# Will this change to a Trainium2 kernel pass its check?

The kernel runs 3 model parts in a row (stable3, qwenmoe, mobilellm) on the 8 cores of one Trainium2 chip. It is written with Tile and Bass and kept as a source tree under src/, which a build step joins into one file. The check builds it, runs it in the instruction-level simulator with the race detector on, and compares the outputs with a reference. The source before the change passes.

## The change

~~~diff
--- a/src/qwenmoe/config.py
+++ b/src/qwenmoe/config.py
@@ -1,11 +1,13 @@
 from src.common.stream import Load
 D, F = 2048, 352
 EXPERTS = 4
-J = 4
+J = 2
 TILES = 16
+CHUNKS = TILES // J
 HID = [128, 128, 96]
 GATE, UP = (0, 2), (1, 3)
 HALVES = 2
+STEP = CHUNKS // HALVES
 A = [(0, 384), (384, 384), (768, 384)]
 B = [(1152, 448), (1600, 448)]
 DOWN_A, DOWN_B = (4, 5, 6), (5, 6)
@@ -17,16 +19,18 @@
         for name in ("gate", "up"):
             w = matrix(ins, name, e).rearrange("(c p j) n -> p c (j n)", p=128, j=J)
             for h in range(HALVES):
-                src = w[:, 2 * h:2 * h + 2]
-                out.append(Load(f"qw_{name}{e}{h}", [128, 2, J * F], lambda t, src=src: [(t[:], src)]))
+                src = w[:, STEP * h:STEP * h + STEP]
+                out.append(Load(f"qw_{name}{e}{h}", [128, STEP, J * F], lambda t, src=src: [(t[:], src)]))
     return out
 def loads_down(ins, part, cols):
     first, end = cols[0][0], cols[-1][0] + cols[-1][1]
+    cut = {"a": 640, "b": 512}[part]
     out = []
     for e in range(EXPERTS):
         w = matrix(ins, "down", e)[:, first:end]
         main, tail = w[0:256].rearrange("(k p) n -> p k n", p=128), w[256:352]
-        out.append(Load(f"qw_down_{part}{e}", [128, 3, end - first],
-                        lambda t, main=main, tail=tail: [(t[:, 0:2, :], main), (t[:96, 2, :], tail)]))
+        def pieces(t, main=main, tail=tail):
+            return [(dst[..., a:b], src[..., a:b]) for a, b in ((0, cut), (cut, end - first)) for dst, src in ((t[:, 0:2, :], main), (t[:96, 2, :], tail))]
+        out.append(Load(f"qw_down_{part}{e}", [128, 3, end - first], pieces))
     return out
 
--- a/src/qwenmoe/experts.py
+++ b/src/qwenmoe/experts.py
@@ -1,5 +1,5 @@
 from src.common.kit import ACT, ALU
-from src.qwenmoe.config import EXPERTS, F, GATE, HALVES, HID, J, UP
+from src.qwenmoe.config import CHUNKS, F, GATE, HALVES, HID, J, STEP, UP
 def matmuls(kit, e, free):
     nc, mem, stream = kit.nc, kit.mem, kit.stream
     ht = mem["ht2"][:].rearrange("p r (k u t) -> p k u r t", k=16, u=2)
@@ -10,13 +10,13 @@
         for h in range(HALVES):
             load = f"qw_{name}{e}{h}"
             w = stream.wait(nc.tensor, load)
-            for c in (2 * h, 2 * h + 1):
+            for c in range(STEP * h, STEP * h + STEP):
                 for j in range(J):
                     for m, rows in enumerate(HID):
                         at = F * j + 128 * m
-                        mm = nc.tensor.matmul(mem.bank[bank][:rows, 96 * m:96 * m + 96], lhsT=w[:, c % 2, at:at + rows],
+                        mm = nc.tensor.matmul(mem.bank[bank][:rows, 96 * m:96 * m + 96], lhsT=w[:, c % STEP, at:at + rows],
                                               rhs=ht[:, J * c + j], start=c == 0 and j == 0 and m == 0,
-                                              stop=c == 3 and j == J - 1, skip_group_check=True)
+                                              stop=c == CHUNKS - 1 and j == J - 1, skip_group_check=True)
                         began = began or kit.lines["pe"].inc(mm)
             stream.free(mm, load)
         free = []
--- a/src/qwenmoe/head.py
+++ b/src/qwenmoe/head.py
@@ -32,8 +32,8 @@
         flipped = []
         for half, b in enumerate(FLIP):
             ps = mem.bank[b][:].bitcast(BF16)
-            for j in (2 * half, 2 * half + 1):
-                op = nc.tensor.transpose(ps[:, 128 * (j % 2):128 * (j % 2) + 128], h[:, j:512:4], kit.c16["ident"])
+            for j in range(2):
+                op = nc.tensor.transpose(ps[:, 128 * j:128 * j + 128], h[:, 256 * half + j:256 * half + 256:2], kit.c16["ident"])
             flipped.append(pe.inc(op))
         ends = []
         for half, (eng, line, copy) in enumerate(((nc.vector, dve, nc.vector.tensor_copy), (nc.scalar, act, nc.scalar.copy))):
--- a/src/schedule.py
+++ b/src/schedule.py
@@ -30,7 +30,7 @@
         second_layer(kit, mem, x)
         third_layer(kit, mem, x)
 def first_layer(kit, mem, x):
-    stable3.run(kit, "qw_gate11")
+    stable3.run(kit, "qw_up31")
     x.at("y0 parts").rows_to_owners((mem["got1"], mem["part1"]))
 def second_layer(kit, mem, x):
     vectors.spread(kit)
--- a/src/stable3/config.py
+++ b/src/stable3/config.py
@@ -18,7 +18,7 @@
     wd = ins["stable3_w_down"]
     for d in range(3):
         src = wd[256 * d:256 * d + 256, 0:MAIN].rearrange("(k p) n -> p k n", p=128)
-        out.append(Load(f"st_down{d}", [128, PER_LOAD, MAIN], lambda t, src=src: [(t[:], src)]))
-    out.append(Load("st_down3", [96, 1, MAIN], lambda t: [(t[:, 0, :], wd[768:864, 0:MAIN])]))
+        out.append(Load(f"st_down{d}", [128, PER_LOAD, MAIN], lambda t, src=src: [(t[..., a:a + 1024], src[..., a:a + 1024]) for a in (0, 1024)]))
+    out.append(Load("st_down3", [96, 1, MAIN], lambda t: [(t[:, 0, a:a + 1024], wd[768:864, a:a + 1024]) for a in (0, 1024)]))
     return out
 
~~~

## Review

The change alters the row split of the gate and up weights, the pieces of the down loads, the transposes in head.py and the name passed to stable3.run. The config files import Load from src/common/stream.py. How does the stream place a load, issue its pieces, count its semaphore and reuse its slot?

~~~text
$ cat -n src/common/stream.py | sed -n '1,70p'
1	from dataclasses import dataclass, field
2	from src.common.arena import RING, size_of
3	from src.common.kit import BF16
4	from src.common.lines import Line
5	SEMS = 16
6	@dataclass
7	class Load:
8	    name: str
9	    shape: list
10	    pieces: object
11	    tensor: object = None
12	    ready: int = 0
13	    line: object = None
14	    after: int = -1
15	    dmas: list = field(default_factory=list)
16	class Stream:
17	    def __init__(self, kit, loads):
18	        self.kit, self.loads, self.issued, self.released = kit, loads, 0, 0
19	        self.by_name = {ld.name: ld for ld in loads}
20	        self.lines = [Line(kit.tc, f"load{i}") for i in range(SEMS)]
21	        for line in self.lines:
22	            kit.lines[line.name] = line
23	        self.freed = kit.lines["freed"] = Line(kit.tc, "freed")
24	        self.plan()
25	    def plan(self):
26	        at, spans, counts = 0, [], [0] * SEMS
27	        for i, ld in enumerate(self.loads):
28	            n = size_of(ld.shape, BF16)
29	            if at + n > RING:
30	                at = 0
31	            ld.tensor = self.kit.mem.put(f"w{i}", ld.shape, BF16, self.kit.mem.ring_at + at)
32	            over = [k for k, (a, b) in enumerate(spans) if a < at + n and at < b]
33	            ld.after = max([i - SEMS] + over)
34	            spans.append((at, at + n))
35	            at += n
36	            ld.line, ld.dmas = self.lines[i % SEMS], ld.pieces(ld.tensor)
37	            counts[i % SEMS] += 16 * len(ld.dmas)
38	            ld.ready = counts[i % SEMS]
39	        for i in range(1, len(self.loads)):
40	            self.loads[i].after = max(self.loads[i].after, self.loads[i - 1].after)
41	    def issue(self, upto, hold=None):
42	        sync = self.kit.nc.sync
43	        if hold:
44	            hold[0].wait(sync, hold[1])
45	        last = self.loads.index(self.by_name[upto])
46	        while self.issued <= last:
47	            ld = self.loads[self.issued]
48	            if ld.after >= 0:
49	                self.freed.wait(sync, ld.after + 1)
50	            for dst, src in ld.dmas:
51	                count = ld.line.inc(sync.dma_start(out=dst, in_=src), 16)
52	            assert count == ld.ready
53	            self.issued += 1
54	    def wait(self, engine, name):
55	        ld = self.by_name[name]
56	        ld.line.wait(engine, ld.ready)
57	        return ld.tensor
58	    def free(self, inst, name):
59	        assert self.loads[self.released].name == name, (name, self.loads[self.released].name)
60	        self.released += 1
61	        self.freed.inc(inst)
62	    def count_of(self, name):
63	        return self.loads.index(self.by_name[name]) + 1
64	    def begin(self):
65	        self.first = self.released, self.issued
66	    def ends(self, sec):
67	        for i in range(self.first[0], self.released):
68	            sec.ends(self.freed, i + 1, self.loads[i].tensor)
69	        for ld in self.loads[max(self.released, self.first[1]):self.issued]:
70	            sec.ends(ld.line, ld.ready, ld.tensor)
~~~

The change alters the transposes of src/qwenmoe/head.py. Which tile do the transposes read, and where and in which index order are their results copied?

~~~text
$ cat -n src/qwenmoe/head.py | sed -n '1,50p'
1	from src.common.kit import ACT, ALU, BF16
2	from src.common.lines import section
3	FOLD, SUM, FLIP = (0, 1), 2, (3, 4)
4	def run(kit):
5	    nc, mem, lines = kit.nc, kit.mem, kit.lines
6	    pe, act, dve, pool = (lines[n] for n in ("pe", "act", "dve", "pool"))
7	    st, y0, h = mem["stat"], mem["y0"], mem["h2"]
8	    with section(kit, "qw_head") as sec:
9	        folded = []
10	        for half, b in enumerate(FOLD):
11	            for n in range(4):
12	                at = 512 * n + 256 * half
13	                mm = nc.tensor.matmul(mem.bank[b][32 * n:32 * n + 32, 0:256], lhsT=kit.c16["fold12"][:96, :], rhs=mem["got1"][:, at:at + 256],
14	                                      start=True, stop=True, tile_position=(0, 32 * n))
15	            folded.append(pe.inc(mm))
16	        pe.wait(nc.vector, folded[0])
17	        left = dve.inc(nc.vector.tensor_copy(out=y0[:, 0:256], in_=mem.bank[FOLD[0]][:, 0:256]))
18	        pe.wait(nc.scalar, folded[1])
19	        right = act.inc(nc.scalar.copy(out=y0[:, 256:512], in_=mem.bank[FOLD[1]][:, 0:256]))
20	        dve.wait(nc.scalar, left)
21	        act.wait(nc.scalar, right)
22	        squares = act.inc(nc.scalar.activation(out=mem["sq2"][:], in_=y0[:], func=ACT.Square, accum_out=st[:, 40:41]))
23	        act.wait(nc.tensor, squares)
24	        summed = pe.inc(nc.tensor.matmul(mem.bank[SUM][:, 0:1], lhsT=kit.c32["same32"], rhs=st[:, 40:41], start=True, stop=True))
25	        pe.wait(nc.vector, summed)
26	        var = dve.inc(nc.vector.tensor_scalar(out=st[:, 41:42], in0=mem.bank[SUM][:, 0:1], scalar1=1.0 / 2048, scalar2=1e-6, op0=ALU.mult, op1=ALU.add))
27	        dve.wait(nc.gpsimd, var)
28	        rstd = pool.inc(nc.gpsimd.tensor_tensor(out=st[:, 42:43], in0=st[:, 41:42], in1=mem["minus_half"][:, 0:1], op=ALU.pow))
29	        pool.wait(nc.vector, rstd)
30	        normed = dve.inc(nc.vector.scalar_tensor_tensor(out=h[:], in0=y0[:], scalar=st[:, 42:43], in1=mem["gain2"][:], op0=ALU.mult, op1=ALU.mult))
31	        dve.wait(nc.tensor, normed)
32	        flipped = []
33	        for half, b in enumerate(FLIP):
34	            ps = mem.bank[b][:].bitcast(BF16)
35	            for j in (2 * half, 2 * half + 1):
36	                op = nc.tensor.transpose(ps[:, 128 * (j % 2):128 * (j % 2) + 128], h[:, j:512:4], kit.c16["ident"])
37	            flipped.append(pe.inc(op))
38	        ends = []
39	        for half, (eng, line, copy) in enumerate(((nc.vector, dve, nc.vector.tensor_copy), (nc.scalar, act, nc.scalar.copy))):
40	            pe.wait(eng, flipped[half])
41	            dst = mem["h2t"][:].rearrange("p (n j) t -> p j n t", n=4)[:, 2 * half:2 * half + 2]
42	            src = mem.bank[FLIP[half]][:].bitcast(BF16)[:, 0:256].rearrange("p (j n t) -> p j n t", j=2, n=4)[:, :, :, 0:12]
43	            for j in range(2):
44	                op = copy(out=dst[:, j], in_=src[:, j])
45	            ends.append((line, line.inc(op)))
46	        for line, count in ends:
47	            for name in ("got1", "sq2", "stat", "y0", "h2", "h2t", "tab16", "tab32", "gain2", "minus_half"):
48	                sec.ends(line, count, mem[name])
49	            for b in (*FOLD, SUM, *FLIP):
50	                sec.ends(line, count, mem.bank[b])
~~~

In src/schedule.py the change alters the name given to stable3.run. What is the order of the layers and which loads does the stream take?

~~~text
$ cat -n src/schedule.py | sed -n '1,64p'
1	from concourse.engine_type import EngineType
2	from src.common import consts, outputs, vectors
3	from src.common.arena import Arena
4	from src.common.exchange import Exchange, row_pieces
5	from src.common.kit import Kit
6	from src.common.lines import Line
7	from src.common.stream import Stream
8	from src.mobilellm import attend, finish, keys, mlp, out, project
9	from src.mobilellm import config as mobilellm_config
10	from src.mobilellm.config import MINE
11	from src.qwenmoe import config as qwenmoe_config
12	from src.qwenmoe import head
13	from src.qwenmoe import layer as qwenmoe
14	from src.stable3 import config as stable3_config
15	from src.stable3 import layer as stable3
16	from src.stable3 import rest as stable3_rest
17	def loads(ins):
18	    b = qwenmoe_config.loads_down(ins, "b", qwenmoe_config.B)
19	    return (stable3_config.loads(ins) + qwenmoe_config.loads_in(ins) + qwenmoe_config.loads_down(ins, "a", qwenmoe_config.A)
20	            + mobilellm_config.loads_project(ins) + mobilellm_config.loads_past(ins, "k") + mobilellm_config.loads_past(ins, "v")
21	            + b[:2] + mobilellm_config.loads_out(ins) + b[2:] + mobilellm_config.loads_mlp(ins) + stable3_rest.loads(ins))
22	def run(tc, ins, outs):
23	    kit = Kit(tc, ins, outs)
24	    mem = kit.mem = Arena(kit.nc)
25	    kit.lines = {name: Line(tc, name) for name in ("xin", "tab", "vin", "small", "place", "pe", "act", "dve", "pool")}
26	    with mem.stack, tc.manual_schedule(engines={EngineType.Pool, EngineType.SP}), Exchange(kit) as x:
27	        kit.stream = Stream(kit, loads(ins))
28	        consts.embed(kit)
29	        first_layer(kit, mem, x)
30	        second_layer(kit, mem, x)
31	        third_layer(kit, mem, x)
32	def first_layer(kit, mem, x):
33	    stable3.run(kit, "qw_gate11")
34	    x.at("y0 parts").rows_to_owners((mem["got1"], mem["part1"]))
35	def second_layer(kit, mem, x):
36	    vectors.spread(kit)
37	    head.run(kit)
38	    x.at("h2").slots_to_all(mem["ht2"], mem["h2t"])
39	    qwenmoe.run(kit, "mo_k")
40	    x.at("y1 parts").features_to_owners(mem["gotf"], mem["part_a"], MINE)
41	def third_layer(kit, mem, x):
42	    nc, outs = kit.nc, kit.outs
43	    project.run(kit, "qw_down_b1")
44	    x.at("qkv parts").sequences_to_owners(mem["gq"], mem["pq"])
45	    x.at("y0 rows").to_rank0(row_pieces(mem["out0"], mem["y0"], 4, 512))
46	    keys.run(kit)
47	    attend.run(kit, "mo_up")
48	    x.at("mix").slots_to_all(mem["mt_all"], mem["mt"])
49	    qwenmoe.rest_begin(kit)
50	    out.run(kit, "mo_down")
51	    x.at("h4").mine_to_all(mem["h4a"], mem["h4b"], mem["pay"], mem["ss_row"], mem["ss_all"])
52	    qwenmoe.rest_end(kit)
53	    mlp.run(kit, "st_rest")
54	    x.at("mlp parts").features_to_owners(mem["got4"], mem["part4"], MINE)
55	    stable3_rest.run(kit)
56	    x.at("row parts").rows_to_owners((mem["got_a"], mem["part_a"]), (mem["got_o"], mem["part_o"]))
57	    finish.run(kit)
58	    x.at("y2 rows").to_rank0([(lambda r: mem["out2"][:, MINE * r:MINE * r + MINE], mem["y2"][:])])
59	    nc.sync.dma_start(out=outs[2][:, :], in_=mem["out2"][:])
60	    outputs.rows(kit)
61	    x.at("rest rows").to_rank0(row_pieces(mem["out1"], mem["y1a"], 3, 384) + row_pieces(mem["out1"], mem["y1b"], 2, 448, 1152)
62	                               + row_pieces(mem["out0"], mem["y0r"], 1, 512, 2048))
63	    nc.sync.dma_start(out=outs[0][:, :], in_=mem["out0"][:])
64	    nc.sync.dma_start(out=outs[1][:, :], in_=mem["out1"][:])
~~~

What does stable3.run in src/stable3/layer.py do with the load name that the change moves from qw_gate11 to qw_up31?

~~~text
$ cat -n src/stable3/layer.py | sed -n '1,35p'
1	from src.common import vectors
2	from src.common.consts import WIDTH
3	from src.common.lines import section
4	from src.stable3 import down, gate_up, norm
5	def run(kit, upto):
6	    nc, mem, lines = kit.nc, kit.mem, kit.lines
7	    with section(kit, "stable3") as sec:
8	        kit.x_ready = lines["xin"].inc(nc.sync.dma_start(out=mem["x_all"][:], in_=kit.ins["stable3_x"][:, :]), 16)
9	        lines["tab"].inc(nc.sync.dma_start(out=mem["tab32"][:], in_=kit.table[:, 0:WIDTH]), 16)
10	        for i, name in enumerate(("stable3_g_m", "stable3_b_m")):
11	            src = kit.ins[name].rearrange("(c f) -> c f", c=5)
12	            lines["vin"].inc(nc.scalar.dma_start(out=mem["vec_in"][5 * i:5 * i + 5, :], in_=src), 16)
13	        pool = lines["pool"]
14	        pool.wait(nc.gpsimd, pool.inc(nc.gpsimd.memset(mem["minus_half"][:], -0.5)))
15	        kit.stream.issue("st_down3")
16	        std = norm.stats(kit)
17	        vectors.load(kit)
18	        for name in ("out0", "out1", "out2"):
19	            sec.ends(pool, pool.inc(nc.gpsimd.memset(mem[name][:], 0.0)), mem[name])
20	        vec = norm.gains(kit)
21	        ready = norm.flip(kit, std, vec)
22	        up_done = gate_up.matmuls(kit, ready)
23	        down.seed(kit)
24	        hid = gate_up.hidden(kit, up_done)
25	        done = down.matmuls(kit, hid)
26	        down.store(kit, done)
27	        kit.stream.issue(upto)
28	        for line in (lines["act"], lines["dve"]):
29	            for name in ("x_all", "stat", "z1", "ht1", "silu1", "hid1", "part1", "tab16", "tab32", "vec_in", "vec1f", "minus_half"):
30	                sec.ends(line, line.total, mem[name])
31	            for b in range(8):
32	                sec.ends(line, line.total, mem.bank[b])
33	        for name in ("rows", "gates_in"):
34	            sec.ends(lines["small"], lines["small"].total, mem[name])
35	        sec.ends(lines["place"], 16, mem["place32"])
~~~

In stable3/layer.py line 27 run issues loads up to the given name on the sync queue, and stream.py line 49 makes sync wait on freed first when the load's after is at least 0. Schedule line 34 puts the exchange after it. Which ring size and addresses does the arena give?

~~~text
$ cat -n src/common/arena.py | sed -n '1,57p'
1	from contextlib import ExitStack
2	from src.common.consts import WIDTH
3	from src.common.kit import BF16, F32
4	FIXED = {
5	    "tab32": ([128, WIDTH], F32), "tab16": ([128, WIDTH], BF16), "place": ([128, 4, 96], BF16), "minus_half": ([128, 12], F32),
6	    "stat": ([128, 64], F32), "x_all": ([96, 2560], BF16), "vec_in": ([10, 512], BF16), "rows": ([4, 864], BF16), "gates_in": ([96, 3], BF16), "vec1f": ([128, 2, 20], F32),
7	    "hid1": ([128, 7, 96], BF16), "y0": ([128, 512], BF16), "gain2": ([128, 512], BF16), "gates": ([128, 3, 96], F32),
8	    "hid2": ([128, 12, 96], BF16), "part_a": ([96, 1152], BF16), "part_o": ([96, 1408], BF16),
9	    "got_a": ([96, 1152], BF16), "got_o": ([96, 1408], BF16), "y1a": ([96, 384], BF16), "y1b": ([64, 448], BF16), "y0r": ([32, 512], BF16),
10	    "xt": ([128, 2, 48], BF16), "xg": ([128, 2, 48], BF16), "sq3": ([128, 2, 48], F32), "ga": ([128, 2], F32), "turn": ([128, 128], BF16),
11	    "gm": ([128, 2], F32), "qk": ([128, 384], BF16), "v_new": ([32, 384], BF16), "qt": ([128, 3, 4, 6], BF16),
12	    "p": ([108, 193], F32), "pb": ([108, 193], BF16), "pt": ([96, 2, 108], BF16), "dg": ([108, 108], BF16), "pn": ([6, 108], BF16),
13	    "mt": ([128, 9, 6], BF16), "mt_all": ([128, 8, 54], BF16), "x2": ([128, 2, 48], F32), "sq4": ([128, 2, 48], F32), "pay": ([128, 2, 48], BF16),
14	    "ss_row": ([1, 48], F32), "ss_all": ([8, 48], F32), "h4a": ([128, 8, 48], BF16), "h4b": ([128, 48], BF16), "rdiag": ([48, 48], F32),
15	    "r4": ([128, 48], F32), "gate4": ([128, 144], F32), "up4": ([128, 144], F32), "silu4": ([128, 144], F32), "hid4": ([128, 3, 48], BF16),
16	    "part4": ([48, 1152], BF16), "got4": ([48, 8, 144], BF16), "y2": ([48, 144], BF16), "out2": ([48, 1152], BF16),
17	    "got1": ([96, 2048], BF16), "ht2": ([128, 8, 192], BF16), "gotf": ([48, 8, 144], BF16), "gq": ([48, 1922], BF16),
18	    "out0": ([96, 2560], BF16), "out1": ([96, 2048], BF16),
19	}
20	ZONES = {
21	    "low": {
22	        "z1": (0, [96, 2560], BF16), "ht1": (5120, [128, 20, 96], BF16), "silu1": (8960, [128, 672], F32), "part1": (11648, [96, 2048], BF16),
23	        "kt": (0, [128, 18, 194], BF16), "sparse": (7008, [128, 18 * 134], BF16), "pq": (11840, [48, 1922], BF16), 
24	    },
25	    "high": {
26	        "h2": (0, [128, 512], BF16), "h2t": (1024, [128, 16, 12], BF16), "turn_parts": (1408, [128, 2, 128], F32), "sq2": (2432, [128, 512], F32),
27	        "place32": (4480, [128, 4, 96], F32),
28	        "silu2": (0, [128, 2, 288], F32), "tmp2": (2304, [128, 288], F32),
29	    },
30	}
31	RING = 112 * 1024
32	def size_of(shape, dtype):
33	    n = 4 if dtype == F32 else 2
34	    for d in shape[1:]:
35	        n *= d
36	    return -(-n // 32) * 32
37	class Arena:
38	    def __init__(self, nc):
39	        self.nc, self.stack, self.t = nc, ExitStack(), {}
40	        self.start = -(-nc.sbuf_base // 32) * 32
41	        at = 0
42	        for name, (shape, dtype) in FIXED.items():
43	            self.put(name, shape, dtype, at)
44	            at += size_of(shape, dtype)
45	        for uses in ZONES.values():
46	            for name, (offset, shape, dtype) in uses.items():
47	                self.put(name, shape, dtype, at + offset)
48	            at += max(offset + size_of(shape, dtype) for offset, shape, dtype in uses.values())
49	        self.ring_at = at
50	        self.total = at + RING
51	        self.fence = self.stack.enter_context(nc.sbuf_tensor("arena", [128, self.total // 2], BF16))
52	        self.bank = [self.stack.enter_context(nc.psum_tensor(f"bank{i}", [128, 512], F32)) for i in range(8)]
53	    def put(self, name, shape, dtype, at):
54	        self.t[name] = self.nc.alloc_sbuf_tensor_at(name, shape, dtype, offset=self.start + at)
55	        return self.t[name]
56	    def __getitem__(self, name):
57	        return self.t[name]
~~~

stream.py lines 32 and 33 derive the wait of a load from the loads it overlaps in the ring and from i - SEMS. Which shapes and order do the stable3 loads have?

~~~text
$ cat -n src/stable3/config.py | sed -n '1,23p'
1	from src.common.stream import Load
2	D, F = 2560, 864
3	CHUNKS, J = 5, 4
4	TILES = CHUNKS * J
5	HID = [128] * 6 + [96]
6	GATE, UP = (0, 1), (2, 3)
7	FLIP = (4, 5, 6, 7)
8	VEC = 0
9	DOWN = (4, 5, 6, 7)
10	MAIN = 2048
11	PER_LOAD = 2
12	def loads(ins):
13	    out = []
14	    for c in range(CHUNKS):
15	        for name in ("gate", "up"):
16	            w = ins[f"stable3_w_{name}"].rearrange("(c p j) n -> c p (j n)", p=128, j=J)[c]
17	            out.append(Load(f"st_{name}{c}", [128, J * F], lambda t, w=w: [(t[:], w)]))
18	    wd = ins["stable3_w_down"]
19	    for d in range(3):
20	        src = wd[256 * d:256 * d + 256, 0:MAIN].rearrange("(k p) n -> p k n", p=128)
21	        out.append(Load(f"st_down{d}", [128, PER_LOAD, MAIN], lambda t, src=src: [(t[:], src)]))
22	    out.append(Load("st_down3", [96, 1, MAIN], lambda t: [(t[:, 0, :], wd[768:864, 0:MAIN])]))
23	    return out
~~~

The list of loads in schedule.py lines 19 to 21 continues with the qwenmoe loads. In which order do they stand and what were the pieces before the change?

~~~text
$ cat -n src/qwenmoe/config.py | sed -n '1,31p'
1	from src.common.stream import Load
2	D, F = 2048, 352
3	EXPERTS = 4
4	J = 4
5	TILES = 16
6	HID = [128, 128, 96]
7	GATE, UP = (0, 2), (1, 3)
8	HALVES = 2
9	A = [(0, 384), (384, 384), (768, 384)]
10	B = [(1152, 448), (1600, 448)]
11	DOWN_A, DOWN_B = (4, 5, 6), (5, 6)
12	def matrix(ins, name, e):
13	    return ins[f"qwenmoe_w_{name}"][e] if e < 3 else ins[f"qwenmoe_w_s{name[0]}"]
14	def loads_in(ins):
15	    out = []
16	    for e in range(EXPERTS):
17	        for name in ("gate", "up"):
18	            w = matrix(ins, name, e).rearrange("(c p j) n -> p c (j n)", p=128, j=J)
19	            for h in range(HALVES):
20	                src = w[:, 2 * h:2 * h + 2]
21	                out.append(Load(f"qw_{name}{e}{h}", [128, 2, J * F], lambda t, src=src: [(t[:], src)]))
22	    return out
23	def loads_down(ins, part, cols):
24	    first, end = cols[0][0], cols[-1][0] + cols[-1][1]
25	    out = []
26	    for e in range(EXPERTS):
27	        w = matrix(ins, "down", e)[:, first:end]
28	        main, tail = w[0:256].rearrange("(k p) n -> p k n", p=128), w[256:352]
29	        out.append(Load(f"qw_down_{part}{e}", [128, 3, end - first],
30	                        lambda t, main=main, tail=tail: [(t[:, 0:2, :], main), (t[:96, 2, :], tail)]))
31	    return out
~~~

With RING 114688 bytes, loads 0 to 13 end at 10*6912+3*8192+4096=97792, and loads 14 to 16 end at 97792+3*5632=114688. Loads 17 to 29 restart at 0 and end at 13*5632=73216, with indexes 16 apart on one line, so each has after at most 13: no freed wait on a qwenmoe load. The change alters the loop of experts.py over chunks. How do the matmuls wait, index ht and release the loads?

~~~text
$ cat -n src/qwenmoe/experts.py | sed -n '1,51p'
1	from src.common.kit import ACT, ALU
2	from src.qwenmoe.config import EXPERTS, F, GATE, HALVES, HID, J, UP
3	def matmuls(kit, e, free):
4	    nc, mem, stream = kit.nc, kit.mem, kit.stream
5	    ht = mem["ht2"][:].rearrange("p r (k u t) -> p k u r t", k=16, u=2)
6	    began = None
7	    for name, bank in (("gate", GATE[e % 2]), ("up", UP[e % 2])):
8	        for line, count in free:
9	            line.wait(nc.tensor, count)
10	        for h in range(HALVES):
11	            load = f"qw_{name}{e}{h}"
12	            w = stream.wait(nc.tensor, load)
13	            for c in (2 * h, 2 * h + 1):
14	                for j in range(J):
15	                    for m, rows in enumerate(HID):
16	                        at = F * j + 128 * m
17	                        mm = nc.tensor.matmul(mem.bank[bank][:rows, 96 * m:96 * m + 96], lhsT=w[:, c % 2, at:at + rows],
18	                                              rhs=ht[:, J * c + j], start=c == 0 and j == 0 and m == 0,
19	                                              stop=c == 3 and j == J - 1, skip_group_check=True)
20	                        began = began or kit.lines["pe"].inc(mm)
21	            stream.free(mm, load)
22	        free = []
23	    return began
24	def hidden(kit, e, silu_read, tmp_read):
25	    nc, mem = kit.nc, kit.mem
26	    act, dve, freed = kit.lines["act"], kit.lines["dve"], kit.lines["freed"]
27	    s, tmp = mem["silu2"][:, e % 2, :], mem["tmp2"]
28	    g, u = mem.bank[GATE[e % 2]], mem.bank[UP[e % 2]]
29	    parts = ((128, 0, 192), (96, 192, 288))
30	    freed.wait(nc.scalar, kit.stream.count_of(f"qw_gate{e}1"))
31	    dve.wait(nc.scalar, silu_read)
32	    for rows, a, b in parts:
33	        silu = nc.scalar.activation(out=s[:rows, a:b], in_=g[:rows, a:b], func=ACT.Silu)
34	    silu = act.inc(silu)
35	    act.wait(nc.vector, silu)
36	    dve.wait(nc.vector, tmp_read)
37	    freed.wait(nc.vector, kit.stream.count_of(f"qw_up{e}1"))
38	    hid = mem["hid2"][:, 3 * e:3 * e + 3, :].rearrange("p m t -> p (m t)")
39	    for rows, a, b in parts:
40	        out = tmp if e < 3 else hid
41	        last = nc.vector.tensor_tensor(out=out[:rows, a:b], in0=s[:rows, a:b], in1=u[:rows, a:b], op=ALU.mult)
42	    read = dve.inc(last)
43	    if e == 3:
44	        return silu, read, read
45	    dve.wait(nc.vector, read)
46	    for rows, a, b in parts:
47	        n = (b - a) // 96
48	        gates = mem["gates"][:rows, e:e + 1, :].broadcast_to([rows, n, 96])
49	        last = nc.vector.tensor_tensor(out=hid[:rows, a:b].rearrange("p (n t) -> p n t", n=n), in0=tmp[:rows, a:b].rearrange("p (n t) -> p n t", n=n),
50	                                       in1=gates, op=ALU.mult)
51	    return silu, read, dve.inc(last)
~~~

stream.py line 54 gives the wait of a line from lines.py. How do inc, wait and section work?

~~~text
$ cat -n src/common/lines.py | sed -n '1,30p'
1	from contextlib import contextmanager
2	class Line:
3	    def __init__(self, tc, name):
4	        self.sem = tc.alloc_semaphore(name)
5	        self.name = name
6	        self.total = 0
7	        self.entry = 0
8	    def inc(self, inst, n=1):
9	        inst.then_inc(self.sem, n)
10	        self.total += n
11	        return self.total
12	    def wait(self, engine, count):
13	        engine.wait_ge(self.sem, max(0, count - self.entry))
14	class Section:
15	    def __init__(self):
16	        self.done = {}
17	    def ends(self, line, count, *tensors):
18	        self.done.setdefault((line.sem, count - line.entry), []).extend(t[:] for t in tensors)
19	@contextmanager
20	def section(kit, name):
21	    for line in kit.lines.values():
22	        line.entry = line.total
23	    kit.stream.begin()
24	    sec = Section()
25	    with kit.tc.tile_critical(name=name, done=sec.done):
26	        yield sec
27	        kit.stream.ends(sec)
28	        for line in kit.lines.values():
29	            if line.total > line.entry:
30	                sec.done.setdefault((line.sem, line.total - line.entry), [])
~~~

The change cuts the pieces of the stable3 down loads at 1024. Does stable3/down.py wait for the whole ready count and in which order does it release loads 10 to 13?

~~~text
$ cat -n src/stable3/down.py | sed -n '1,31p'
1	from src.stable3.config import DOWN, HID
2	def seed(kit):
3	    nc, mem = kit.nc, kit.mem
4	    for n, b in enumerate(DOWN):
5	        nc.tensor.matmul(mem.bank[b][:96, :], lhsT=kit.c16["eighth"][:96, 0:96], rhs=mem["x_all"][:, 512 * n:512 * n + 512],
6	                         start=True, stop=False)
7	def matmuls(kit, hid_ready):
8	    nc, mem, pe, stream = kit.nc, kit.mem, kit.lines["pe"], kit.stream
9	    done = []
10	    for i in range(7):
11	        load = f"st_down{i // 2}"
12	        if i % 2 == 0:
13	            w = stream.wait(nc.tensor, load)
14	        kit.lines["dve"].wait(nc.tensor, hid_ready[i])
15	        for n, b in enumerate(DOWN):
16	            mm = nc.tensor.matmul(mem.bank[b][:96, :], lhsT=mem["hid1"][:HID[i], i, :], rhs=w[:HID[i], i % 2, 512 * n:512 * n + 512],
17	                                  start=False, stop=i == 6)
18	            if i == 6 and n < 3:
19	                done.append(pe.inc(mm))
20	        if i % 2 == 1 or i == 6:
21	            stream.free(mm, load)
22	    return done
23	def store(kit, done):
24	    nc, mem = kit.nc, kit.mem
25	    for n, b in enumerate(DOWN):
26	        eng, line, op = ((nc.scalar, kit.lines["act"], nc.scalar.copy), (nc.vector, kit.lines["dve"], nc.vector.tensor_copy))[n % 2]
27	        if n < 3:
28	            kit.lines["pe"].wait(eng, done[n])
29	        else:
30	            kit.lines["freed"].wait(eng, kit.stream.count_of("st_down3"))
31	        line.inc(op(out=mem["part1"][:, 512 * n:512 * n + 512], in_=mem.bank[b][:96, :]))
~~~

Loads 17 to 29 overwrite the ring under loads 0 to 10. Does stable3/gate_up.py release loads 0 to 9 behind the matmuls that read them, and on which engine?

~~~text
$ cat -n src/stable3/gate_up.py | sed -n '1,44p'
1	from src.common.kit import ACT, ALU
2	from src.stable3.config import CHUNKS, GATE, HID, J, TILES, UP
3	def spot(mem, banks, m):
4	    return mem.bank[banks[m // 4]][:HID[m], 96 * (m % 4):96 * (m % 4) + 96]
5	def matmuls(kit, ht_ready):
6	    nc, mem, pe, stream = kit.nc, kit.mem, kit.lines["pe"], kit.stream
7	    up_done = []
8	    for c in range(CHUNKS):
9	        for name, banks in (("gate", GATE), ("up", UP)):
10	            load = f"st_{name}{c}"
11	            w = stream.wait(nc.tensor, load)
12	            if name == "gate":
13	                line, count = ht_ready[c]
14	                line.wait(nc.tensor, count)
15	            last = c == CHUNKS - 1
16	            pairs = [(j, m) for m in range(7) for j in range(J)] if last else [(j, m) for j in range(J) for m in range(7)]
17	            for i, (j, m) in enumerate(pairs):
18	                k = J * c + j
19	                at = 864 * j + 128 * m
20	                mm = nc.tensor.matmul(spot(mem, banks, m), lhsT=w[:, at:at + HID[m]], rhs=mem["ht1"][:, k, :],
21	                                      start=k == 0 and m % 4 == 0, stop=k == TILES - 1, skip_group_check=True)
22	                if i == len(pairs) - 1:
23	                    stream.free(mm, load)
24	                elif last and name == "up" and j == J - 1:
25	                    up_done.append(pe.inc(mm))
26	    return up_done
27	def hidden(kit, up_done):
28	    nc, mem = kit.nc, kit.mem
29	    act, dve, pe, freed = kit.lines["act"], kit.lines["dve"], kit.lines["pe"], kit.lines["freed"]
30	    s, hid = mem["silu1"], mem["hid1"]
31	    freed.wait(nc.scalar, kit.stream.count_of("st_gate4"))
32	    out = []
33	    for rows, tiles in ((128, (0, 4)), (128, (4, 6)), (96, (6, 7))):
34	        a, b = tiles
35	        bank, cols = a // 4, slice(96 * (a % 4), 96 * (a % 4) + 96 * (b - a))
36	        silu = act.inc(nc.scalar.activation(out=s[:rows, 96 * a:96 * b], in_=mem.bank[GATE[bank]][:rows, cols], func=ACT.Silu))
37	        act.wait(nc.vector, silu)
38	        if b == 4:
39	            pe.wait(nc.vector, up_done[3])
40	        else:
41	            freed.wait(nc.vector, kit.stream.count_of("st_up4"))
42	        dst = hid[:rows, a:b, :].rearrange("p m t -> p (m t)")
43	        out.append(dve.inc(nc.vector.tensor_tensor(out=dst, in0=s[:rows, 96 * a:96 * b], in1=mem.bank[UP[bank]][:rows, cols], op=ALU.mult)))
44	    return [out[0]] * 4 + [out[1]] * 2 + [out[2]]
~~~

The stream waits in stable3/down.py line 13 use the full ready count of stream.py line 38. Load 13 ends at 32 on its line after the change and load 29 adds 16. Does the check of the changed kernel pass?

## Verdict

1. The change moves issue of ten more loads into stable3, cuts some DMAs in pieces, and takes J=2 with matching transposes.
2. Sync block: loads 0 to 13 end at 10*6912+3*8192+4096=97792; loads 14 to 16 fill 3*5632 up to 114688; loads 17 to 29 restart at 0 and end at 73216. stream.py lines 32 to 40 then give after at most 29-16=13, so freed >= 14 suffices. stable3 releases 14 loads. No wait needs qwenmoe.
3. Overwrite: loads 17 to 29 lie over loads 0 to 10. The freed wait (stream.py 49) stands on the last matmul of each load (gate_up.py 23, down.py 21).
4. Shared counts: load 29 shares a line with load 13, now 2*16=32. The extra 16 start after freed reaches 14, behind the wait for 32. Other pairs are 16 apart too, and ready counts all pieces.
5. Across sections lines.py 13 waits for 0, but stream.py 69 lists loads 14 to 29 in done.
6. Values: transposes put feature 512n+256*half+2p+j in slot 4n+2*half+j. Weights use 256c+2p+j with slot 2c+j, c=2n+half. They agree. Bytes per load stay 5632.
7. Pieces cover 0 to 1152, 896 and 2048.
8. The sync wait weighs most and comes out closed.

Forecast: passes.

## The check

~~~text
tile_stack_stable3_qwenmoe_mobilellm.py: 29 modules, 1278 lines
Relative error of output 0 in the simulator: 3.066e-03
Relative error of output 1 in the simulator: 4.716e-03
Relative error of output 2 in the simulator: 6.300e-03
1 passed
~~~

## What the pass rests on

The check passed with relative errors of 3.066e-03, 4.716e-03 and 6.300e-03. In stream.py line 33 the term i - SEMS is what orders a load behind the wait for the earlier load on its line. What does the stub of the race detector show of SemaphoreRace?

~~~text
$ grep -rnE 'SemaphoreRace|[Ss]emaphore race|same queue|in.order|fifo|FIFO' lib/concourse/race_detector.pyi
(library or docs, not printed)
~~~

Do the docs show how two DMAs of one queue that share a semaphore are judged?

~~~text
$ grep -rnE 'SemaphoreRace|semaphore race|RaceCondition|race detector' docs
(library or docs, not printed)
~~~

The stub at race_detector.pyi line 42 shows that SemaphoreRace is a kind of RaceCondition, and the docs lines do not show how two DMAs of one queue on one semaphore are judged. That stays open. Does the check fail when the ten moved loads lose just the i - SEMS term of stream.py line 33?

Loads 20 to 29 are the ones moved into stable3. Each shares its line with the load 16 places earlier. The term i - SEMS in stream.py line 33 holds its DMA until that earlier load is released, hence until its wait has passed. With just the overlaps, load 20 at 16896 to 22528 follows load 3 (20736 to 27648), while load 4 on the same line may still be awaited. Its 16 increments can then meet the wait for load 4, a semaphore race.

~~~diff
--- a/src/common/stream.py
+++ b/src/common/stream.py
@@ -30,7 +30,7 @@
                 at = 0
             ld.tensor = self.kit.mem.put(f"w{i}", ld.shape, BF16, self.kit.mem.ring_at + at)
             over = [k for k, (a, b) in enumerate(spans) if a < at + n and at < b]
-            ld.after = max([i - SEMS] + over)
+            ld.after = max(([] if 20 <= i <= 29 else [i - SEMS]) + over)
             spans.append((at, at + n))
             at += n
             ld.line, ld.dmas = self.lines[i % SEMS], ld.pieces(ld.tensor)
~~~

The build should pass and the race detector should stop the run with SemaphoreRace on a load line such as load4, between the wait of the tensor engine for load 4 and the increments of load 20.

~~~text
tile_stack_stable3_qwenmoe_mobilellm.py: 29 modules, 1278 lines
E   concourse.bass_interp.WorkerRaceCondition: Worker process crashed during simulation: 1 (exit code 1), 2 (exit code 1), 3 (exit code 1), 4 (exit code 1), 5 (exit code 1), 6 (exit code 1), 7 (exit code 1), 8 (exit code 1)
E   Worker 1 raised bass_rust.SemaphoreRace: SP (I-711) increments semaphore 125:load4 from 16 to 32 and is not ordered after PE (I-460)'s wait for it >= 16, which can be met by SP (I-232) (incremented it to 16) and also by this update: on hardware the wait may pass after either.
E   (The other workers' errors are in this exception's `raised`, and on stderr.)
1 failed
~~~

## Why

The changed kernel passed. In src/common/stream.py line 33, i - SEMS makes the sync queue wait on freed until the load 16 places earlier on the same line is released, so its wait has passed. For loads 20 to 29, newly issued in stable3 by qw_up31, the run without this term failed: SemaphoreRace on load4, where an increment from 16 to 32 was not ordered after the tensor engine's wait for 16. The runs do not isolate the overlap waits, the done entries for loads 14 to 29, the cut pieces, or the match between the J=2 weights and the transposes in head.py.

In these runs, sharing sixteen load semaphores held while each load from the seventeenth on waited for the release of the load 16 places earlier, and a race on load4 was reported when ten loads lost that term.

Read before the verdict: src/common/stream.py:1-70, src/qwenmoe/head.py:1-50, src/schedule.py:1-64, src/stable3/layer.py:1-35, src/common/arena.py:1-57, src/stable3/config.py:1-23, src/qwenmoe/config.py:1-31, src/qwenmoe/experts.py:1-51, src/common/lines.py:1-30, src/stable3/down.py:1-31, src/stable3/gate_up.py:1-44.
